# Will this change to a Trainium2 kernel pass its check?

The kernel runs 3 model parts in a row (switch, bloom560, glmedge) on the 8 cores of one Trainium2 chip. It is written with Tile and Bass and kept as a source tree under src/, which a build step joins into one file. The check builds it, runs it in the instruction-level simulator with the race detector on, and compares the outputs with a reference. The source before the change passes.

## The change

~~~diff
--- a/src/bloom560/attention.py
+++ b/src/bloom560/attention.py
@@ -17,7 +17,7 @@
         if u % 4 == 0:
             self.wait_for(u // 4, Q, K)
         if u in (8, 9):
-            self.wait_for(3, Q if u == 8 else TURNED)
+            self.wait_for(u - 6, TURNED)
         super().score(u)
     def turn(self, u, *only):
         if u == 1:
@@ -47,7 +47,7 @@
     k.dve.wait(k.nc.scalar, biases)
     k.dve.wait(k.nc.vector, biases)
     last = {}
-    zero, one, two, three = (Projection(k, c, banks, last) for c, banks in enumerate(((3, 1, 5, 7), (3, 1, 1, 3), (3, 1, 1, 1), (1, 3, 3, 3))))
+    zero, one, two, three = (Projection(k, c, banks, last) for c, banks in enumerate(((3, 1, 5, 7), (3, 1, 1, 3), (3, 1, 1, 1), (3, 3, 3, 3))))
     for m in (K, Q):
         zero.project(m)
         zero.take(m)
@@ -57,15 +57,15 @@
         (1, "score"): lambda: (one.take(K), one.project(Q)),
         (1, "mix"): zero.turn,
         (2, "score"): lambda: (one.take(Q), one.project(V)),
-        (3, "score"): lambda: (one.take(V), two.project(K)),
+        (3, "score"): lambda: one.take(V),
         (3, "turn"): one.turn,
-        (4, "score"): lambda: (two.take(K), two.project(Q)),
-        (5, "score"): lambda: (two.take(Q), two.project(V)),
-        (6, "score"): lambda: (two.take(V), three.project(K)),
-        (6, "turn"): two.turn,
+        (4, "score"): lambda: two.project(K),
+        (5, "score"): lambda: (two.take(K), two.project(Q)),
+        (6, "score"): lambda: (two.take(Q), two.project(V)),
+        (6, "mix"): lambda: (two.take(V), three.project(K)),
         (7, "score"): lambda: (three.take(K), three.project(Q)),
-        (7, "turn"): lambda: (three.take(Q), three.project(V)),
-        (7, "mix"): lambda: three.take(V),
-        (8, "score"): three.turn,
+        (7, "turn"): two.turn,
+        (8, "score"): lambda: (three.take(Q), three.project(V)),
+        (8, "mix"): lambda: (three.take(V), three.turn()),
     })
 
~~~

## Review

The diff moves projection steps between units, changes one bank of the fourth Projection and the wait for unit 8 in src/bloom560/attention.py; the rewritten line names the same wait as before for unit 9. This read of that file asks how wait_for, score, turn and the step table are written around those hunks.

~~~text
$ cat -n src/bloom560/attention.py | sed -n '1,80p'
1	from src.bloom560.qkv import K, Q, TURNED, V, Projection
2	from src.common.softmax import Units
3	class Attention(Units):
4	    order = [(h, 2 * c + i) for c in range(3) for h in range(2) for i in range(2)] + [(1, 7), (0, 7), (1, 6), (0, 6)]
5	    units = [(h, i, 128 * i + 128) for h, i in order]
6	    on_dve = (1, 3, 5, 7, 9, 11, 13)
7	    def __init__(self, k, projections):
8	        super().__init__(k)
9	        a, self.projections = k.a, projections
10	        self.key, self.v = a.k2, a.v2
11	        self.s, self.p, self.pt, self.nat, self.negm, self.rec, self.back = a.s2, a.p2, a.pt2, a.nat2, a.negm2, a.rec2, a.ident
12	    def wait_for(self, c, *what):
13	        for m in what:
14	            for counter, tick in self.projections[c].ticks[m]:
15	                counter.wait(self.k.nc.tensor, tick)
16	    def score(self, u):
17	        if u % 4 == 0:
18	            self.wait_for(u // 4, Q, K)
19	        if u in (8, 9):
20	            self.wait_for(3, Q if u == 8 else TURNED)
21	        super().score(u)
22	    def turn(self, u, *only):
23	        if u == 1:
24	            self.wait_for(0, V)
25	        super().turn(u, *only)
26	    def mix(self, u):
27	        if u % 4 == 0:
28	            self.wait_for(u // 4, TURNED)
29	        super().mix(u)
30	    def place(self, u):
31	        return 2 * self.units[u][0] + self.units[u][1] % 2
32	    def q(self, head, tile):
33	        return (self.k.a.qb2 if head else self.k.a.qa2)[:, 128 * tile : 128 * tile + 128]
34	    def bias(self, head, tile, n):
35	        return self.k.a.alibi2[:, head, 1024 - n : 1024]
36	    def weights(self, p, j):
37	        return p[:, 128 * j : 128 * j + 128]
38	    def sent(self, g, i, n, turned, on_act):
39	        pairs = []
40	        for h in range(2):
41	            lo, hi = max(i, 2 * h), min(i + n, 2 * h + 2)
42	            if lo < hi:
43	                out = self.k.a.mix2[64 * h : 64 * h + 64, 4 * (lo % 2) : 4 * (lo % 2 + hi - lo), 32 * g : 32 * g + 32]
44	                pairs.append((out, turned[:, 128 * (lo - i) : 128 * (hi - i)].rearrange("p (s j) -> p s j", j=32)))
45	        return pairs
46	def attention(k, biases):
47	    k.dve.wait(k.nc.scalar, biases)
48	    k.dve.wait(k.nc.vector, biases)
49	    last = {}
50	    zero, one, two, three = (Projection(k, c, banks, last) for c, banks in enumerate(((3, 1, 5, 7), (3, 1, 1, 3), (3, 1, 1, 1), (1, 3, 3, 3))))
51	    for m in (K, Q):
52	        zero.project(m)
53	        zero.take(m)
54	    zero.project(V)
55	    Attention(k, (zero, one, two, three)).run({
56	        (0, "score"): lambda: (zero.take(V), one.project(K)),
57	        (1, "score"): lambda: (one.take(K), one.project(Q)),
58	        (1, "mix"): zero.turn,
59	        (2, "score"): lambda: (one.take(Q), one.project(V)),
60	        (3, "score"): lambda: (one.take(V), two.project(K)),
61	        (3, "turn"): one.turn,
62	        (4, "score"): lambda: (two.take(K), two.project(Q)),
63	        (5, "score"): lambda: (two.take(Q), two.project(V)),
64	        (6, "score"): lambda: (two.take(V), three.project(K)),
65	        (6, "turn"): two.turn,
66	        (7, "score"): lambda: (three.take(K), three.project(Q)),
67	        (7, "turn"): lambda: (three.take(Q), three.project(V)),
68	        (7, "mix"): lambda: three.take(V),
69	        (8, "score"): three.turn,
70	    })
~~~

The read showed wait_for walking the ticks of a Projection on nc.tensor, waits at units 8 and 9 before super().score, and the step table of lines 55-70. Line 1 imports Projection from src.bloom560.qkv. Which PSUM banks do project, take and turn use there, and what does the shared dict last guard?

~~~text
$ cat -n src/bloom560/qkv.py | sed -n '1,60p'
1	from src.bloom560.config import KIN
2	from src.common.arena import BF
3	from src.common.kernel import ACTF, ALU
4	Q, K, V, TURNED = range(4)
5	N = 256
6	class Projection:
7	    def __init__(self, k, c, banks, last):
8	        self.k, self.c, self.banks, self.ticks, self.last = k, c, banks, {}, last
9	        self.cols, self.z = slice(N * c, N * c + N), getattr(k.a, f"zall2_{c}")[:].rearrange("p r k j -> p k r j")
10	    def bank(self, m):
11	        for counter, tick in self.last.get(self.banks[m], ()):
12	            counter.wait(self.k.nc.tensor, tick)
13	        return self.k.a.bank(self.banks[m])
14	    def project(self, m):
15	        a, nc = self.k.a, self.k.nc
16	        out = self.bank(m)[:, 0:N].rearrange("p (r j) -> p r j", r=8)
17	        for t in range(KIN):
18	            last = nc.tensor.matmul(out, a.wqkv2[:, t, m, :], self.z[:, t, :, :], start=t == 0, stop=t == KIN - 1)
19	        self.projected = self.k.pe(last)
20	    def take(self, m):
21	        k, a, v, s = self.k, self.k.a, self.k.nc.vector, self.k.nc.scalar
22	        bank, head_a, head_b = a.bank(self.banks[m])[:, 0:N], slice(0, 64), slice(64, 128)
23	        k.pe.wait(s if m == V else v, self.projected)
24	        if m == V:
25	            ticks = [(k.act, k.act(s.activation(a.vt2[:, self.cols], bank, ACTF.Identity, bias=a.bias2[:, 2:3])))]
26	        elif m == K:
27	            ticks = [(k.dve, k.dve(v.tensor_scalar(a.k2[:, self.cols], bank, a.bias2[:, 1:2], None, op0=ALU.add)))]
28	        else:
29	            k.pe.wait(s, self.projected)
30	            one = k.act(s.activation(a.qa2[head_a, self.cols], bank[head_a, :], ACTF.Identity, bias=a.bias2[head_a, 3:4], scale=0.125))
31	            two = k.dve(v.tensor_scalar(a.qb2[head_b, self.cols], bank[head_b, :], a.bias2[head_b, 0:1], 0.125, op0=ALU.add, op1=ALU.mult))
32	            ticks = [(k.act, one), (k.dve, two)]
33	        self.ticks[m] = self.last[self.banks[m]] = ticks
34	    def turn(self):
35	        k, a, c, nc = self.k, self.k.a, self.c, self.k.nc
36	        for counter, tick in self.ticks[V]:
37	            counter.wait(nc.tensor, tick)
38	        self.bank(TURNED)
39	        vt = a.bank(self.banks[TURNED], dtype=BF)[:, 0:N]
40	        for i in range(2):
41	            last = nc.tensor.transpose(vt[:, 128 * i : 128 * i + 128], a.vt2[:, N * c + 128 * i : N * c + 128 * i + 128], a.ident[:])
42	        k.pe.wait(nc.scalar, k.pe(last))
43	        out = a.v2[:, 2 * c : 2 * c + 2, :, 0:64]
44	        self.ticks[TURNED] = self.last[self.banks[TURNED]] = [(k.act, k.act(nc.scalar.copy(out, vt.rearrange("p (i h e) -> p i h e", i=2, h=2))))]
~~~

Line 2 of src/bloom560/attention.py imports Units from src.common.softmax, the base of score, turn, mix and run. Which banks do score, turn and mix write, and which waits precede score and turn?

~~~text
$ cat -n src/common/softmax.py | sed -n '1,70p'
1	from src.common.arena import BF
2	from src.common.kernel import ACTF, ALU
3	from src.common.warm import warm
4	COLUMNS = (slice(0, 65), slice(65, 130))
5	def spread(half, i, n, turned):
6	    if n == 4:
7	        return [(half.rearrange("p s (b j) -> p b s j", b=2), turned.rearrange("p (b s j) -> p b s j", b=2, s=8))]
8	    pairs, at = [], 0
9	    while n:
10	        m, b, s = 2 - i % 2 if n > 1 else 1, i // 2, 4 * (i % 2)
11	        pairs.append((half[:, s : s + 4 * m, 32 * b : 32 * b + 32], turned[:, at : at + 128 * m].rearrange("p (s j) -> p s j", j=32)))
12	        i, n, at = i + m, n - m, at + 128 * m
13	    return pairs
14	class Units:
15	    key = v = s = p = pt = nat = negm = rec = back = None
16	    units = on_dve = ()
17	    def __init__(self, k):
18	        self.k, self.t, self.last = k, {}, len(self.units) - 1
19	    def wait(self, engine, *key):
20	        counter, tick = self.t[key]
21	        counter.wait(engine, tick)
22	    def place(self, u):
23	        return self.units[u][1] % 4
24	    def mixed(self, u):
25	        return (6 + u // 4 % 2 if u < self.last else 7 - u // 4 % 2), self.place(u)
26	    def halves(self, u):
27	        n = self.units[u][2] // 128
28	        mid = (n + 1) // 2 if u == self.last else n
29	        return [(i, lo, hi, bank) for i, lo, hi, bank in ((0, 0, mid, 4 + u % 2), (1, mid, n, 0)) if lo < hi]
30	    def score(self, u):
31	        k, nc, (head, tile, n) = self.k, self.k.nc, self.units[u]
32	        if u >= 2:
33	            self.wait(nc.tensor, "max", u - 2)
34	        out = k.a.bank(2 * (u % 2), 2)
35	        for x in range(0, n, 512):
36	            last = nc.tensor.matmul(out[:, x : min(n, x + 512)], self.q(head, tile), self.key[:, x : min(n, x + 512)], start=True, stop=True)
37	        self.t["score", u] = k.pe, k.pe(last)
38	    def maximum(self, u):
39	        k, v, (head, tile, n) = self.k, self.k.nc.vector, self.units[u]
40	        self.wait(v, "score", u)
41	        if u >= 2:
42	            self.wait(v, "exp", u - 2, 0)
43	        self.t["max", u] = k.dve, k.dve(v.tensor_tensor_reduce(
44	            out=self.s[:, u % 2, 0:n], in0=k.a.bank(2 * (u % 2), 2)[:, 0:n], in1=self.bias(head, tile, n), scale=-1.0, scalar=3.0e38,
45	            op0=ALU.add, op1=ALU.min, accum_out=self.negm[:, u : u + 1],
46	        ))
47	    def exp(self, u):
48	        k, s = self.k, self.k.nc.scalar
49	        self.wait(s, "max", u)
50	        if u >= 2:
51	            self.wait(s, "turn", u - 2, 0)
52	        for i, lo, hi, _ in self.halves(u):
53	            x = slice(128 * lo, 128 * hi)
54	            self.t["exp", u, i] = k.act, k.act(s.activation(self.p[:, u % 2, x], self.s[:, u % 2, x], ACTF.Exp, bias=self.negm[:, u : u + 1], scale=-1.0))
55	    def turn(self, u, only=slice(None)):
56	        k, nc = self.k, self.k.nc
57	        for i, lo, hi, bank in self.halves(u)[only]:
58	            self.wait(nc.tensor, "exp", u, i)
59	            if u >= 2:
60	                self.wait(nc.tensor, *(("max", u - 1) if i else ("copy", u - 2, 0)))
61	            for j in range(lo, hi):
62	                last = nc.tensor.transpose(k.a.bank(bank, dtype=BF)[:, 128 * (j - lo) : 128 * (j - lo) + 128], self.weights(self.p[:, u % 2, :], j), k.a.ident[:])
63	            self.t["turn", u, i] = k.pe, k.pe(last)
64	    def copy(self, u):
65	        k, nc = self.k, self.k.nc
66	        on_dve = u in self.on_dve or u == self.last
67	        eng, c, copy = (nc.vector, k.dve, nc.vector.tensor_copy) if on_dve else (nc.scalar, k.act, nc.scalar.copy)
68	        for i, lo, hi, bank in self.halves(u):
69	            self.wait(eng, "turn", u, i)
70	            if u >= 2 and not i:
~~~

Score of unit u writes banks 2*(u%2) and, above 512 columns, the next one; turn writes 4+u%2, but bank 0 for the second half of the last unit; mixed names bank 6 or 7; Projection banks 1 and 3 lie in the score pairs, guarded between projection steps through last in bank(). When does run call each stage and each table step, and what do copy and mix wait for?

~~~text
$ cat -n src/common/softmax.py | sed -n '70,130p'
70	            if u >= 2 and not i:
71	                self.wait(eng, "mix", u - 2)
72	            self.t["copy", u, i] = c, c(copy(self.pt[:, u % 2, 128 * lo : 128 * hi], k.a.bank(bank, dtype=BF)[:, 0 : 128 * (hi - lo)]))
73	    def mix(self, u):
74	        k, nc, (bank, place), taken = self.k, self.k.nc, self.mixed(u), COLUMNS[self.units[u][0]]
75	        if u % 4 == 0 and u >= 8:
76	            self.wait(nc.tensor, "sent", u - 8)
77	        if u == self.last:
78	            self.wait(nc.tensor, "sent", u - 7)
79	        out, v, n = k.a.bank(bank)[:, 128 * place : 128 * place + 65], self.v[:].rearrange("p j h e -> p j (h e)"), self.units[u][2] // 128
80	        for i, lo, hi, _ in self.halves(u):
81	            self.wait(nc.tensor, "copy", u, i)
82	            for j in range(lo, hi):
83	                last = nc.tensor.matmul(out, self.pt[:, u % 2, 128 * j : 128 * j + 128], v[:, j, taken], start=j == 0, stop=j == n - 1)
84	        self.t["mix", u] = k.pe, k.pe(last)
85	    def places(self, first, n):
86	        lo = min(self.mixed(u)[1] for u in range(first, first + n))
87	        return slice(lo, lo + n)
88	    def normalize(self, first, n):
89	        k, v, at = self.k, self.k.nc.vector, self.places(first, n)
90	        out = k.a.bank(self.mixed(first)[0]).rearrange("p (u e) -> p u e", u=4)[:, at, :]
91	        self.wait(v, "mix", first + n - 1)
92	        k.dve.wait(v, k.dve(v.reciprocal(self.rec[:, at], out[:, :, 64])))
93	        self.t["nat", first] = k.dve, k.dve(v.tensor_tensor(self.nat[:, at, :], out[:, :, 0:64], self.rec[:, at].unsqueeze(2).broadcast_to([128, n, 64]), op=ALU.mult))
94	    def send(self, first, n, on_act=False):
95	        k, nc, at, head = self.k, self.k.nc, self.places(first, n), self.units[first][0]
96	        self.wait(nc.tensor, "nat", first)
97	        turned = k.a.bank(self.mixed(first)[0], dtype=BF)[0:64, 0:512]
98	        for u in range(at.start, at.stop):
99	            last = nc.tensor.transpose(turned[:, 128 * u : 128 * u + 128], self.nat[:, u, :], self.back[:])
100	        eng, c = (nc.scalar, k.act) if on_act else (nc.vector, k.dve)
101	        k.pe.wait(eng, k.pe(last))
102	        for out, in_ in self.sent(first // 4, at.start, n, turned[:, 128 * at.start : 128 * at.stop], on_act):
103	            last = self.deliver(eng, head, out, in_, on_act)
104	        self.t["sent", first] = c, c(last)
105	    def deliver(self, eng, head, out, in_, on_act):
106	        return eng.copy(out, in_) if on_act else eng.tensor_copy(out, in_)
107	    def run(self, beside):
108	        n = self.last + 1
109	        for step in range(n):
110	            at = lambda place: beside[step, place]() if (step, place) in beside else None
111	            self.score(step)
112	            self.maximum(step)
113	            if step >= 1:
114	                self.exp(step - 1)
115	            at("score")
116	            if step >= 2:
117	                self.turn(step - 2)
118	                self.copy(step - 2)
119	            at("turn")
120	            if step >= 3:
121	                self.mix(step - 3)
122	            at("mix")
123	            if step % 4 == 3 and step >= 7:
124	                self.normalize(step - 7, 4)
125	            if step % 4 == 0 and step >= 8:
126	                self.send(step - 8, 4)
127	        self.exp(n - 1)
128	        self.turn(n - 2)
129	        self.copy(n - 2)
130	        self.turn(n - 1, slice(0, 1))
~~~

The lines showed run's order: score, maximum, exp, the score step, turn, copy, turn step, mix, mix step. Some projects now read wqkv2 and zall2 later, some takes write k2, qa2, qb2 and vt2 later, and the turns of two and three write v2 later. Where in src/ do these tiles lie, and what else touches them?

~~~text
$ grep -rnE 'wqkv2|zall2|vt2|\bv2\b|k2\b|qa2|qb2|bias2|mix2|attention\(' src
src/bloom560/sections.py:25:        pe="ps ident vrows wraw2 ba2 wext2 bx2 wqkv2 zall2_0 zall2_1 zall2_2 zall2_3 vt2 qa2 qb2 k2 p2 pt2 v2 nat2 zeros",
src/bloom560/sections.py:26:        act="ps zeros bias2 qa2 vt2 v2 s2 negm2 p2 pt2 mix2",
src/bloom560/sections.py:27:        dve="ps cols bias2 qa2 qb2 k2 v2 alibi2 negm2 s2 pt2 rec2 nat2 mix2",
src/bloom560/sections.py:31:        touch(k, pe="wqkv2", act="qa2 vt2 v2 p2", dve="k2 qb2 s2 mix2")
src/bloom560/sections.py:40:        attention.attention(k, biases)
src/bloom560/sections.py:51:        rest(k, "mix2")
src/bloom560/plan.py:6:    **stack(WQ2, ("wraw2", [3, 6, 128], BF), ("wqkv2", [6, 3, 128], BF), end=A0),
src/bloom560/plan.py:12:        ("y0b", [768], BF), ("z2", [768], BF), ("z2t", [4, 6, 32], BF), ("qa2", [1024], BF), ("qb2", [1024], BF), ("k2", [1024], BF),
src/bloom560/plan.py:13:        ("vt2", [1024], BF), ("v2", [8, 2, 65], BF), ("nat2", [4, 64], BF), end=A0 + 22_016,
src/bloom560/plan.py:15:    **stack(A0 + 22_016, *((f"zall2_{c}", [8, 6, 32], BF) for c in range(4)), ("mix2", [8, 128], BF), ("got2", [8, 128], BF)),
src/bloom560/plan.py:21:        ("gm2", [8], BF), ("bm2", [8], BF), ("gm2f", [8], F32), ("bm2f", [8], F32), ("negm2", [16], F32), ("rec2", [8], F32), ("bias2", [4], F32), ("st2", [4, 6], F32), ("mv2", [2], F32), ("shift2", [1], F32), end=A0 + 48_160,
src/bloom560/attention.py:10:        self.key, self.v = a.k2, a.v2
src/bloom560/attention.py:33:        return (self.k.a.qb2 if head else self.k.a.qa2)[:, 128 * tile : 128 * tile + 128]
src/bloom560/attention.py:43:                out = self.k.a.mix2[64 * h : 64 * h + 64, 4 * (lo % 2) : 4 * (lo % 2 + hi - lo), 32 * g : 32 * g + 32]
src/bloom560/attention.py:46:def attention(k, biases):
src/bloom560/prepare.py:13:    v.memset(a.qa2[64:128, :], 0.0)
src/bloom560/prepare.py:14:    v.memset(a.qb2[0:64, :], 0.0)
src/bloom560/prepare.py:15:    k.dve(v.memset(a.v2[:, :, :, 64:65], 1.0))
src/bloom560/prepare.py:38:            out = a.wqkv2[0:43, t - 1, :, :]
src/bloom560/prepare.py:41:            scaled = act(s.activation(a.wqkv2[:, t, :, :], a.wraw2[:, :, t, :], ACTF.Copy, scale=a.ga2f[:, t : t + 1]))
src/bloom560/prepare.py:58:    dve.wait(v, dve(v.tensor_tensor(a.bias2[:, 0:3], a.bank(7)[:, 0:3], a.cols[:, at : at + 3], op=ALU.add)))
src/bloom560/prepare.py:59:    return dve(v.tensor_scalar(a.bias2[:, 3:4], a.bias2[:, 0:1], 0.125, None, op0=ALU.mult))
src/bloom560/qkv.py:9:        self.cols, self.z = slice(N * c, N * c + N), getattr(k.a, f"zall2_{c}")[:].rearrange("p r k j -> p k r j")
src/bloom560/qkv.py:18:            last = nc.tensor.matmul(out, a.wqkv2[:, t, m, :], self.z[:, t, :, :], start=t == 0, stop=t == KIN - 1)
src/bloom560/qkv.py:25:            ticks = [(k.act, k.act(s.activation(a.vt2[:, self.cols], bank, ACTF.Identity, bias=a.bias2[:, 2:3])))]
src/bloom560/qkv.py:27:            ticks = [(k.dve, k.dve(v.tensor_scalar(a.k2[:, self.cols], bank, a.bias2[:, 1:2], None, op0=ALU.add)))]
src/bloom560/qkv.py:30:            one = k.act(s.activation(a.qa2[head_a, self.cols], bank[head_a, :], ACTF.Identity, bias=a.bias2[head_a, 3:4], scale=0.125))
src/bloom560/qkv.py:31:            two = k.dve(v.tensor_scalar(a.qb2[head_b, self.cols], bank[head_b, :], a.bias2[head_b, 0:1], 0.125, op0=ALU.add, op1=ALU.mult))
src/bloom560/qkv.py:41:            last = nc.tensor.transpose(vt[:, 128 * i : 128 * i + 128], a.vt2[:, N * c + 128 * i : N * c + 128 * i + 128], a.ident[:])
src/bloom560/qkv.py:43:        out = a.v2[:, 2 * c : 2 * c + 2, :, 0:64]
src/switch/sections.py:120:        act="ps zeros gm1f hc relu1 eo back wraw2 ga2f wqkv2",
src/switch/sections.py:121:        dve="ps gm1f hc relu1 hid1 eo back alibi2 slope2 ga2 gx2 gm2 bm2 ga2f gx2f gm2f bm2f wqkv2 wext2",
src/schedule.py:20:        quarters = enumerate((a.zall2_0, a.zall2_1, a.zall2_2, a.zall2_3))
src/schedule.py:24:        exchange(k, [(a.got2[:], a.mix2[:])], rearrange=HEADS)
~~~

The grep placed the tiles in src/bloom560/plan.py lines 6-21, the call of attention at src/bloom560/sections.py line 40, and the quarters in src/schedule.py line 20. How do sections.py lines around 40 list zall2_0 to zall2_3, and what runs beside and after attention?

~~~text
$ cat -n src/bloom560/sections.py | sed -n '1,60p'
1	from src.bloom560 import attention, front, load, mlp, outproj, prepare
2	from src.common.kernel import ACTF
3	from src.common.norm import LN_EXP
4	from src.common.order import finished, section
5	from src.common.stream import rest
6	from src.common.warm import touch, warm
7	from src.glmedge import front as glm_front
8	from src.glmedge import load as glm_load
9	from src.glmedge import mlp as glm_mlp
10	from src.switch import combine
11	def begin(k):
12	    with section(
13	        k, "bloom_norm",
14	        pe="ps comb back_in ident z2 zeros",
15	        act="ps zeros y0b mv2 z2t",
16	        dve="ps y0b st2 mv2 z2",
17	    ):
18	        touch(k, pe="comb", act="z2t", dve="y0b z2")
19	        k.act.wait(k.nc.scalar, k.act(k.nc.scalar.activation(k.a.y0b[:, 767:768], k.a.zeros[:, 0:1], ACTF.Copy)))
20	        front.norm(k, *combine.combine(k))
21	        finished(k, k.dve, "z2t")
22	def attend(k):
23	    with section(
24	        k, "bloom_attention",
25	        pe="ps ident vrows wraw2 ba2 wext2 bx2 wqkv2 zall2_0 zall2_1 zall2_2 zall2_3 vt2 qa2 qb2 k2 p2 pt2 v2 nat2 zeros",
26	        act="ps zeros bias2 qa2 vt2 v2 s2 negm2 p2 pt2 mix2",
27	        dve="ps cols bias2 qa2 qb2 k2 v2 alibi2 negm2 s2 pt2 rec2 nat2 mix2",
28	        pool="strip3",
29	    ):
30	        glm_front.constants(k)
31	        touch(k, pe="wqkv2", act="qa2 vt2 v2 p2", dve="k2 qb2 s2 mix2")
32	        biases = prepare.biases(k)
33	        warm(k, 3, 10)
34	        rest(k, "z2t")
35	        load.load_up(k, (6,))
36	        k.dve.wait(k.nc.sync, biases)
37	        load.load_up(k, (2, 7))
38	        load.load_row_biases(k)
39	        load.load_down(k, range(4))
40	        attention.attention(k, biases)
41	def feed(k):
42	    nc = k.nc
43	    with section(
44	        k, "bloom_mlp",
45	        pe="ps zeros ones brow2 ident y0b got2 wo2 z3 h3t hid2 y1b " + " ".join(f"wd2_{i}" for i in range(8)),
46	        act="ps zeros mv2 shift2 z3 h3t gm2f bm2f hid2 cols r3 gate3",
47	        dve="g3 g3f w3u",
48	    ):
49	        gain = glm_load.load_gain(k)
50	        touch(k, pe="wo2 wu2_0 wu2_3 wu2_6 wu2_2 wu2_7 wd2_0 wd2_1", act="hid2", dve="z3 h3t")
51	        rest(k, "mix2")
52	        late = load.load_down(k, range(4, 8))
53	        outproj.begin(k)
54	        warm(k, 2, 4)
55	        ticks = outproj.project(k)
56	        k.pe.wait(nc.sync, ticks[-1])
57	        loaded = glm_load.load_gate_up(k) | {"g": gain}
58	        ready = outproj.norm(k, ticks)
59	        glm_front.own_rows(k)
60	        finished(k, k.dve, "own3")
~~~

Sections.py lists zall2_0 to zall2_3 and wqkv2 for pe in the section header of line 25, and issues load_up and load_down before attention at lines 35-40; what follows in feed sits in its own section. Which addresses in plan.py lie over wqkv2, zall2, vt2, qa2, qb2, k2 and v2?

~~~text
$ cat -n src/bloom560/plan.py | sed -n '1,40p'
1	from src.common.arena import A0, BF, F32, W0, WD2, WO2, WQ2, WU2, stack
2	PLAN = {
3	    **{f"wd2_{c}": (WD2 + 8192 * c, [4, 1024], BF) for c in range(8)},
4	    **{f"wu2_{c}": (WU2 + 8192 * c, [4096], BF) for c in range(8)},
5	    **stack(WO2, ("wo2", [8, 1024], BF)),
6	    **stack(WQ2, ("wraw2", [3, 6, 128], BF), ("wqkv2", [6, 3, 128], BF), end=A0),
7	    **stack(WU2 + 16_384, ("wext2", [3, 6, 128], BF), end=WU2 + 21_504),
8	    **stack(W0 + 40_960, ("s2", [2, 1024], F32), ("p2", [2, 1024], BF), ("pt2", [2, 1024], BF), end=W0 + 57_344),
9	    **stack(W0 + 57_344, ("alibi2", [2, 1024], F32), end=WU2),
10	    **stack(
11	        A0,
12	        ("y0b", [768], BF), ("z2", [768], BF), ("z2t", [4, 6, 32], BF), ("qa2", [1024], BF), ("qb2", [1024], BF), ("k2", [1024], BF),
13	        ("vt2", [1024], BF), ("v2", [8, 2, 65], BF), ("nat2", [4, 64], BF), end=A0 + 22_016,
14	    ),
15	    **stack(A0 + 22_016, *((f"zall2_{c}", [8, 6, 32], BF) for c in range(4)), ("mix2", [8, 128], BF), ("got2", [8, 128], BF)),
16	    **stack(A0 + 22_016, ("hid2", [32, 128], BF), ("h3t", [8, 128], BF), ("z3", [1024], BF)),
17	    **stack(A0 + 38_944, ("y1b", [1024], BF), ("brow2", [2, 1024], BF), end=A0 + 45_088),
18	    **stack(
19	        A0 + 47_136,
20	        ("slope2", [2], BF), ("ga2", [6], BF), ("ba2", [6], BF), ("gx2", [6], BF), ("bx2", [6], BF), ("ga2f", [6], F32), ("gx2f", [6], F32),
21	        ("gm2", [8], BF), ("bm2", [8], BF), ("gm2f", [8], F32), ("bm2f", [8], F32), ("negm2", [16], F32), ("rec2", [8], F32), ("bias2", [4], F32), ("st2", [4, 6], F32), ("mv2", [2], F32), ("shift2", [1], F32), end=A0 + 48_160,
22	    ),
23	}
~~~

Plan.py lines 12-16 give qa2, qb2, k2, vt2, v2 separate ranges from zall2, which line 16 shares with hid2, h3t and z3. Sections.py imports from src.common.kernel, whose counters carry every tick in last. Which counters does it build?

~~~text
$ cat -n src/common/kernel.py | sed -n '1,80p'
1	import concourse.bass as bass
2	from concourse import mybir
3	from src.common.order import Counter
4	from src.common.stream import Stream
5	ALU, ACTF, AX = mybir.AluOpType, mybir.ActivationFunctionType, mybir.AxisListType
6	CORES = [list(range(8))]
7	class Kernel:
8	    def __init__(self, tc, ins, outs, arena):
9	        self.tc, self.nc, self.ins, self.outs, self.a = tc, tc.nc, ins, outs, arena
10	        nc = self.nc
11	        self.stream = Stream(tc)
12	        self.pool, self.pe = Counter(tc, "pool", nc.gpsimd), Counter(tc, "pe", nc.tensor)
13	        self.act, self.dve = Counter(tc, "act", nc.scalar), Counter(tc, "dve", nc.vector)
14	        self.pid = nc.vector.partition_id()
15	        self.half = self.pid % 2
16	        self.half_t = nc.tensor.partition_id() % 2
17	    def find_half(self):
18	        self.half_s = self.nc.scalar.partition_id() % 2
19	    def find_index(self):
20	        self.pid_sp = self.nc.sync.partition_id()
21	        self.half_sp = self.pid_sp % 2
22	def src(ap, offset, *dims):
23	    return bass.AP(ap, offset, [list(d) for d in dims])
24	def chain(nc, out, pairs):
25	    pairs = list(pairs)
26	    for i, (lhsT, rhs) in enumerate(pairs):
27	        last = nc.tensor.matmul(out, lhsT, rhs, start=i == 0, stop=i == len(pairs) - 1)
28	    return last
~~~

Plan.py imports stack and the bases WD2, WO2, WQ2, WU2 and A0 from src.common.arena, which also defines bank. What addresses do these have, and how large is one bank in bank(n) and bank(n, 2)?

~~~text
$ cat -n src/common/arena.py | sed -n '1,60p'
1	from concourse import mybir
2	BF, F32, I32 = mybir.dt.bfloat16, mybir.dt.float32, mybir.dt.int32
3	SIZE = {BF: 2, F32: 4, I32: 4}
4	BYTES = 210_944
5	W0 = 0
6	WD2, WU2, WO2, WQ2 = 0, 65_536, 131_072, 147_456
7	A0 = 158_208
8	C0 = 206_848
9	def nbytes(free, dtype):
10	    n = SIZE[dtype]
11	    for x in free:
12	        n *= x
13	    return n
14	class Arena:
15	    def __init__(self, tc, *plans):
16	        nc = tc.nc
17	        nc.alloc_sbuf_tensor("arena", [128, BYTES], mybir.dt.uint8)
18	        base = nc.sbuf_base - BYTES
19	        self.plan = {}
20	        for plan in plans:
21	            for name, (offset, free, dtype) in plan.items():
22	                assert name not in self.plan and offset % 32 == 0 and offset + nbytes(free, dtype) <= BYTES, name
23	                self.plan[name] = (offset, free, dtype)
24	                setattr(self, name, nc.alloc_sbuf_tensor_at(name, [128, *free], dtype, offset=base + offset))
25	        self.ps = nc.alloc_psum_tensor("ps", [128, 4096], F32)
26	    def first_column(self, name):
27	        column = getattr(self, name)[:]
28	        while len(column.shape) > 2:
29	            column = column[:, 0]
30	        return column[:, 0:1]
31	    def bank(self, b, n=1, dtype=F32):
32	        view = self.ps[:, 512 * b : 512 * (b + n)]
33	        return view if dtype == F32 else view.bitcast(dtype)
34	def stack(base, *items, end=BYTES):
35	    plan, at = {}, base
36	    for name, free, dtype in items:
37	        plan[name] = (at, free, dtype)
38	        at += -(-nbytes(free, dtype) // 32) * 32
39	    assert at <= end, (items[-1][0], at, end)
40	    return plan
~~~

Arena.py makes each bank 512 F32 columns and puts WQ2 at 147456 above WU2, WD2 and WO2; kernel.py builds one Counter each for pool, pe, act and dve. The import points to src/common/order.py. How do Counter, section and finished order ticks, waits and tile accesses?

~~~text
$ cat -n src/common/order.py | sed -n '1,80p'
1	from contextlib import contextmanager
2	class Counter:
3	    def __init__(self, tc, name, engine):
4	        self.sem, self.engine, self.n = tc.alloc_semaphore(name), engine, 0
5	        self.seen = {}
6	    def __call__(self, ins, by=1):
7	        ins.then_inc(self.sem, by)
8	        self.n += by
9	        return self.n
10	    def wait(self, engine, tick):
11	        if tick > self.seen.get(engine, 0):
12	            engine.wait_ge(self.sem, tick)
13	            self.seen[engine] = tick
14	    def reset(self):
15	        self.n, self.seen = 0, {}
16	def finished(k, counter, *names):
17	    k.early.setdefault((counter.sem, counter.n), []).extend(getattr(k.a, x)[:] for x in names)
18	@contextmanager
19	def section(k, name, **uses):
20	    counters = dict(pe=k.pe, act=k.act, dve=k.dve, pool=k.pool)
21	    for c in counters.values():
22	        c.reset()
23	    k.stream.reset()
24	    k.early, done = {}, {}
25	    with k.tc.tile_critical(name=name, done=done):
26	        yield
27	        for which, names in uses.items():
28	            c = counters[which]
29	            assert c.n, (name, which)
30	            done.setdefault((c.sem, c.n), []).extend(getattr(k.a, x)[:] for x in names.split())
31	        for key, tensors in (*k.early.items(), *k.stream.done.items()):
32	            done.setdefault(key, []).extend(tensors)
~~~

Order.py showed one rising count per Counter, wait_ge for the tick, and skipping of lower ticks per engine; the sections declare accesses under tile_critical. The earlier grep pointed to src/schedule.py lines 20-24. What fills the zall2 quarters, and does anything there depend on a step inside attention?

~~~text
$ cat -n src/schedule.py | sed -n '1,40p'
1	from src.bloom560 import sections as bloom
2	from src.common.exchange import Rows, blocks_to_rank0, exchange, on_rank0
3	from src.glmedge import sections as glm
4	from src.switch import sections as switch
5	from src.switch.fallback import fallback, read_flag
6	HEADS, ROWS = "R p S t -> S p R t", "R (S j) a f -> S (R j) a f"
7	def run(k):
8	    a = k.a
9	    y0, y1 = Rows(k, a.y0b, k.outs[0]), Rows(k, a.y1b, k.outs[1])
10	    with k.tc.manual_schedule():
11	        switch.attend(k)
12	        exchange(k, [(a.got1[:], a.mix1[:])], rearrange=HEADS)
13	        switch.dispatch(k)
14	        exchange(k, [(a.sent_in[:], a.sent[:])], rearrange=ROWS, sizes=dict(j=16))
15	        flag = read_flag(k)
16	        switch.expert(k)
17	        exchange(k, [(a.back_in[:], a.back[:])], rearrange=ROWS, sizes=dict(j=16))
18	        fallback(k, flag)
19	        bloom.begin(k)
20	        quarters = enumerate((a.zall2_0, a.zall2_1, a.zall2_2, a.zall2_3))
21	        exchange(k, [(out[:].rearrange("p r k j -> p r (k j)"), a.z2t[:, c, :, :].rearrange("p k j -> p (k j)")) for c, out in quarters], repeat="R p f -> S p R f")
22	        bloom.attend(k)
23	        y0.own()
24	        exchange(k, [(a.got2[:], a.mix2[:])], rearrange=HEADS)
25	        y0.send()
26	        bloom.feed(k)
27	        exchange(k, [(a.x4n[:], a.z4[1:32:2, :])], repeat="R j f -> S (R j) f")
28	        y1.send()
29	        glm.feed(k)
30	        on_rank0(k, lambda: (y0.store(), y1.own()))
31	        exchange(k, [(a.parts3_0[:], a.part3_0[:]), (a.parts3_1[:], a.part3_1[:])], rearrange="R (S j) f -> S (R j) f", sizes=dict(j=16))
32	        glm.finish(k)
33	        on_rank0(k, y1.store)
34	        blocks_to_rank0(k, [(a.y2_0, a.y2all_0, slice(0, 1024)), (a.y2_1, a.y2all_1, slice(1024, 2048))], k.outs[2])
~~~

Schedule.py line 21 fills the four quarters from z2t before bloom.attend at line 22, so no step inside attention feeds them. The earlier read of src/common/softmax.py stopped at line 130 with warm imported at line 3. Which banks does the tail of run write after the last step?

~~~text
$ cat -n src/common/softmax.py | sed -n '126,150p'
126	                self.send(step - 8, 4)
127	        self.exp(n - 1)
128	        self.turn(n - 2)
129	        self.copy(n - 2)
130	        self.turn(n - 1, slice(0, 1))
131	        self.mix(n - 3)
132	        self.turn(n - 1, slice(1, 2))
133	        self.copy(n - 1)
134	        warm(self.k, 1, 1)
135	        self.send(n - 8, 4)
136	        self.mix(n - 2)
137	        self.normalize(n - 4, 3)
138	        self.mix(n - 1)
139	        self.send(n - 4, 3, on_act=True)
140	        self.normalize(n - 1, 1)
141	        self.send(n - 1, 1)
142	        warm(self.k, 1, 5)
~~~

Tail of run (softmax.py 127-142) turns the second half of the last unit into bank 0 and calls warm with 1; none of those lines changed. The projection steps in banks 1 and 3 wait for one another in qkv.py lines 10-13, and the waits at units 8 and 9 name the last projection readers. Tile's internal entry handling of tile_critical was not read. Does the check agree?

## Verdict

1. The change delays two's steps and part of three's, moves three.Q from bank 1 to bank 3, where three's V and TURNED already lay, and makes score 8 wait for two's TURNED in place of three's Q; score 9 still waits for three's TURNED.
2. Bank 1 against scores: arena.bank has 512 columns. Units 0-7 have n at most 512, so their scores touch banks 0 and 2. Score 8 (n=640) first enters bank 1. Before, three.Q was the last projection there; now two.turn is, at (7,"turn"), and its ACT copy tick is what unit 8 awaits.
3. Bank 3: score 9 first enters it. The last projection use is three.turn at (8,"mix"); unit 9 awaits its copy. Score 7 stays in bank 2.
4. Overwrites within banks: Projection.bank waits for last. Bank 1 runs zero.K, one.K, one.V, two.K, two.V, two.TURNED; bank 3 runs zero.Q, one.Q, one.TURNED, two.Q, three.K, Q, V, TURNED. Each take or copy is emitted before the next project or turn in the same bank.
5. Ticks and data: two.Q/K exist before score 8, two.TURNED before mix 8 (step 11), three.Q/K before score 12, three.TURNED before mix 12. self.projected is taken before each new project.
6. Deadlock: every wait read in the moved steps names an earlier emitted tick; schedule.py 21 fills zall2 before attention.
7. Arena: plan.py offsets keep wqkv2 clear of the wd2 and wu2 ranges. Tile's entry waits were not read; likely harmless. The heaviest risk, score 8 over bank 1, is closed by step 2.

Forecast: passes.

## The check

~~~text
tile_stack_switch_bloom560_glmedge.py: 40 modules, 1742 lines
Relative error of output 0 in the simulator: 4.140e-03
Relative error of output 1 in the simulator: 6.874e-03
Relative error of output 2 in the simulator: 7.981e-03
1 passed
~~~

## What the pass rests on

The changed kernel passed, which agrees with the bank chains but does not show which wait carries it. The candidate is the wait for two's TURNED before score 8 in attention.py. Does the race detector flag accesses by missing order or by overlap in simulated time?

~~~text
$ grep -rnE 'RaceCondition|race_detect|vector.?clock|happens.?before' lib/concourse
(library or docs, not printed)
~~~

The grep lines did not show whether missing order or overlap counts; they pointed to race_detector.pyi lines 41-54 for the race classes, with a separate PSUM bank class at line 44. What do these stub lines say of how a pair of accesses is judged?

~~~text
$ cat -n lib/concourse/race_detector.pyi | sed -n '1,80p'
(library or docs, not printed)
~~~

The docstring of PsumBankConflict in the stub names, as one of its two cases, two engines that reach the same PSUM bank inside one 32-partition quadrant without an order between them, whichever bytes they touch and also where they read; how the detector finds an order was not in those lines. This run takes away the unit 8 wait alone and keeps the unit 9 wait. Does the kernel then race in bank 1?

The wait for two's TURNED before score 8 guards bank 1: the ACT copy of two.turn (qkv.py line 44) reads the transposes there, and score 8, with n=640, writes its columns from 512 on into bank 1. The other ticks that waits on nc.tensor name between that copy and score 8 (one's TURNED and copy 4 in mix 4, two's Q and K, max 6) are all emitted before the copy, so they do not order it. Without the wait, the detector should report a race between the copy and the matmul of score 8.

~~~diff
--- a/src/bloom560/attention.py
+++ b/src/bloom560/attention.py
@@ -16,7 +16,7 @@
     def score(self, u):
         if u % 4 == 0:
             self.wait_for(u // 4, Q, K)
-        if u in (8, 9):
+        if u == 9:
             self.wait_for(u - 6, TURNED)
         super().score(u)
     def turn(self, u, *only):
~~~

A data race: the race detector should report RaceCondition or PsumBankConflict in bank 1 between the ACT copy of two.turn (qkv.py line 44) and the tensor matmul of score 8 (softmax.py line 36).

~~~text
tile_stack_switch_bloom560_glmedge.py: 40 modules, 1742 lines
E   concourse.bass_interp.WorkerRaceCondition: Worker process crashed during simulation: 1 (exit code 1), 2 (exit code 1), 3 (exit code 1), 4 (exit code 1), 5 (exit code 1), 6 (exit code 1), 7 (exit code 1), 8 (exit code 1)
E   Worker 1 raised bass_rust.PsumBankConflict: PSUM bank conflict (core 0): PE WRITE(ps) and the earlier Activation READ(ps) both use PSUM bank 1, partitions 0-31, and nothing orders them: the earlier instruction is Activation instruction #112 and engine PE is only synchronized with Activation instructions through #110. Two engines may not access one 2048-byte PSUM bank within the same 32-partition quadrant at the same time, reads included and whether or not their bytes overlap (here partitions 0-127 on Activation and 0-127 on PE): the bank is one single-ported RAM per partition and the hardware does not arbitrate. On trn2 the NEFF runs to completion and NRT reports TRAINIUM_NC_ERROR_TYPE_PSUM_COLLISION (NRT_EXEC_COMPLETED_WITH_ERR, code 1004), a colliding read can return corrupted data and a colliding Activation or DVE write is mostly dropped; measured for every pairing of a PE write, an Activation read or write and a DVE read or write in one block, clean across quadrants and across banks. Order the two with a semaphore wait, or put them on different banks. (neuron-cc's scheduler f
E   Prior Instruction I-2277 : ACT TensorCopy wait:S[pe]>=126 out=[dt.bfloat16@timed_kernel/v2_207_set+520:[[1040, 128], [65, 4], [1, 64]]] in=[dt.bfloat16@ps_set+1024:[[8192, 128], [1, 256]]]  update:S[act]++1 layer=timed_kernel
E   Current Instruction I-2285 :  PE Matmult out=[dt.float32@ps_set+512:[[4096, 128], [1, 128]]] in=[dt.bfloat16@timed_kernel/k2_205_set+512:[[1024, 128], [1, 128]], dt.bfloat16@timed_kernel/qa2_203_set+512:[[1024, 128], [1, 128]]] start_tensor_calc=True stop_tensor_calc=True tile_size=(128, 128) tile_position=(0, 0)  update:S[pe]++1 layer=timed_kernel
E   Prior READ AP: PhysicalAccessPattern(ap=[[8192, 128], [1, 256]], offset=1024, dtype=dt.bfloat16, dynamic_ap_info=None, memref='ps', memsetref='ps_set', shape_register=None, bass_ap=None)
E   Current WRITE AP: PhysicalAccessPattern(ap=[[4096, 128], [1, 128]], offset=512, dtype=dt.float32, dynamic_ap_info=None, memref='ps', memsetref='ps_set', shape_register=None, bass_ap=None)
E   Prior Instruction Traceback:
E     File "test_sim_stack_switch_bloom560_glmedge.py", line 1161, in test_tile_stack_switch_bloom560_glmedge
E       _rtest()
E     File "test_sim_stack_switch_bloom560_glmedge.py", line 867, in test_tile_stack_switch_bloom560_glmedge
E       _ret = tile_stack_switch_bloom560_glmedge_kernel(tc, ins, outs)
E     File "src/main.py:29, in tile_stack_switch_bloom560_glmedge_kernel
E       schedule__run(k)
E     File "src/schedule.py:22, in schedule__run
E       bloom560_sections__attend(k)
E     File "src/bloom560/sections.py:40, in bloom560_sections__attend
E       bloom560_attention__attention(k, biases)
E     File "src/bloom560/attention.py:55, in bloom560_attention__attention
E       bloom560_attention__Attention(k, (zero, one, two, three)).run({
E     File "src/common/softmax.py:119, in run
E       at("turn")
E     File "src/common/softmax.py:110, in <lambda>
E       at = lambda place: beside[step, place]() if (step, place) in beside else None
E     File "src/bloom560/qkv.py:44, in turn
E       self.ticks[bloom560_qkv__TURNED] = self.last[self.banks[bloom560_qkv__TURNED]] = [(k.act, k.act(nc.scalar.copy(out, vt.rearrange("p (i h e) -> p i h e", i=2, h=2))))]
E   Current Instruction Traceback:
E     File "test_sim_stack_switch_bloom560_glmedge.py", line 1161, in test_tile_stack_switch_bloom560_glmedge
E       _rtest()
E     File "test_sim_stack_switch_bloom560_glmedge.py", line 867, in test_tile_stack_switch_bloom560_glmedge
E       _ret = tile_stack_switch_bloom560_glmedge_kernel(tc, ins, outs)
E     File "src/main.py:29, in tile_stack_switch_bloom560_glmedge_kernel
E       schedule__run(k)
E     File "src/schedule.py:22, in schedule__run
E       bloom560_sections__attend(k)
E     File "src/bloom560/sections.py:40, in bloom560_sections__attend
E       bloom560_attention__attention(k, biases)
E     File "src/bloom560/attention.py:55, in bloom560_attention__attention
E       bloom560_attention__Attention(k, (zero, one, two, three)).run({
E     File "src/common/softmax.py:111, in run
E       self.score(step)
...
E       super().score(u)
E     File "src/common/softmax.py:36, in score
E       last = nc.tensor.matmul(out[:, x : min(n, x + 512)], self.q(head, tile), self.key[:, x : min(n, x + 512)], start=True, stop=True)
E   (The other workers' errors are in this exception's `raised`, and on stderr.)
1 failed
~~~

## Why

In src/bloom560/attention.py the change leaves two.turn, not three.Q, as the last projection step in PSUM bank 1; three.turn stays the last in bank 3. Score 8 (n=640) is the first score to reach bank 1, and before it nc.tensor now waits for the act tick of the copy that ends two.turn (src/bloom560/qkv.py line 44). The changed kernel passed. With this wait alone removed, it failed with PsumBankConflict: the score 8 matmul wrote bank 1 with nothing ordering it after that copy. The runs do not isolate the unchanged unit 9 wait or the waits inside Projection.bank.

In the versions that passed, the first bloom560 score to enter bank 1 or bank 3 waited for the last projection reads of that bank; the version lacking this wait for bank 1 failed.

Read before the verdict: src/bloom560/attention.py:1-80, src/bloom560/qkv.py:1-60, src/common/softmax.py:1-70, src/common/softmax.py:70-130, src/bloom560/sections.py:1-60, src/bloom560/plan.py:1-40, src/common/kernel.py:1-80, src/common/arena.py:1-60, src/common/order.py:1-80, src/schedule.py:1-40, src/common/softmax.py:126-150.
